# Will this change to a Trainium2 kernel pass its check?

The kernel runs 3 model parts in a row (switch, bloom560, glmedge) on the 8 cores of one Trainium2 chip. It is written with Tile and Bass and kept as a source tree under src/, which a build step joins into one file. The check builds it, runs it in the instruction-level simulator with the race detector on, and compares the outputs with a reference. The source before the change passes.

## The change

~~~diff
--- a/src/bloom560/mlp.py
+++ b/src/bloom560/mlp.py
@@ -9,12 +9,12 @@
         bank = a.bank(3 + g % 4)
         if g >= 4:
             act.wait(nc.tensor, ticks[g - 4])
-        for m in range(4 * g, 4 * g + 4):
-            for t in range(KT):
-                if g == 0:
-                    ready[t][0].wait(nc.tensor, ready[t][1])
-                w = getattr(a, f"wu2_{t}")
-                last = nc.tensor.matmul(bank[:, 128 * (m % 4) : 128 * (m % 4) + 128], w[:, 512 * g + m % 4 : 512 * g + 512 : 4], a.h3t[:, t, :], start=t == 0, stop=t == KT - 1)
+        steps = [(m, t) for m in range(4) for t in range(KT)]
+        for m, t in steps if g else sorted(steps, key=lambda x: x[1]):
+            if g == 0:
+                ready[t][0].wait(nc.tensor, ready[t][1])
+            w = getattr(a, f"wu2_{t}")
+            last = nc.tensor.matmul(bank[:, 128 * m : 128 * m + 128], w[:, 512 * g + m : 512 * g + 512 : 4], a.h3t[:, t, :], start=t == 0, stop=t == KT - 1, skip_group_check=g == 0)
         pe.wait(s, pe(last))
         for m in range(4 * g, 4 * g + 4):
             last = s.activation(a.hid2[:, m, :], bank[:, 128 * (m % 4) : 128 * (m % 4) + 128], ACTF.Gelu_apprx_tanh, bias=turned(a, "bloom560_b_up", 8 * (m % 4) + g))
--- a/src/bloom560/sections.py
+++ b/src/bloom560/sections.py
@@ -17,6 +17,7 @@
     ):
         touch(k, pe="comb", act="z2t", dve="y0b z2")
         k.act.wait(k.nc.scalar, k.act(k.nc.scalar.activation(k.a.y0b[:, 767:768], k.a.zeros[:, 0:1], ACTF.Copy)))
+        warm(k, 4, 8)
         front.norm(k, *combine.combine(k))
         finished(k, k.dve, "z2t")
 def attend(k):
@@ -29,6 +30,7 @@
     ):
         glm_front.constants(k)
         touch(k, pe="wqkv2", act="qa2 vt2 v2 p2", dve="k2 qb2 s2 mix2")
+        warm(k, 3, 3)
         biases = prepare.biases(k)
         warm(k, 3, 14)
         rest(k, "z2t")
--- a/src/switch/sections.py
+++ b/src/switch/sections.py
@@ -41,6 +41,7 @@
             if i % 2:
                 x.turn(i // 2)
         gain = columns.copy_sixes(k, a.bank(1), sixes)
+        warm(k, 3, 5)
         got_b = load.load_bias(k)
         load.load_out_projection(k)
         load.load_own_tokens(k)
@@ -95,7 +96,7 @@
         route.sender(k)
         outproj.begin(k)
         touch(k, pe="wo1", act="sent", dve="h1", bank=6, spare=5)
-        warm(k, 6, 2)
+        warm(k, 6, 6)
         outproj.select(k, outproj.project(k))
         finished(k, k.act, "sent")
         finished(k, k.dve, "sent")
~~~

## Review

The change adds or lengthens warm calls in two sections files and reorders the matmuls of bloom560/mlp.py for g == 0 into four interleaved groups. Where is warm defined, and which lines of src/ call it?

~~~text
$ grep -rnE '\bwarm\b' src
src/bloom560/sections.py:6:from src.common.warm import touch, warm
src/bloom560/sections.py:33:        warm(k, 3, 14)
src/bloom560/sections.py:53:        warm(k, 2, 4)
src/bloom560/sections.py:72:        warm(k, 3, 10)
src/bloom560/front.py:4:from src.common.warm import warm
src/bloom560/front.py:7:    warm(k, 4, 8)
src/bloom560/outproj.py:5:from src.common.warm import warm
src/bloom560/outproj.py:25:    warm(k, 3, 8)
src/switch/sections.py:8:from src.common.warm import touch, warm
src/switch/sections.py:23:        warm(k, 3, 12)
src/switch/sections.py:98:        warm(k, 6, 2)
src/switch/sections.py:104:        warm(k, 6, 6)
src/switch/sections.py:118:        warm(k, 6, 2)
src/switch/route.py:4:from src.common.warm import warm
src/switch/route.py:12:    warm(k, 6, 1)
src/switch/route.py:23:    warm(k, 6, 3)
src/switch/outproj.py:4:from src.common.warm import warm
src/switch/outproj.py:31:    warm(k, 6, 6)
src/common/warm.py:2:def warm(k, bank, n):
src/common/softmax.py:3:from src.common.warm import warm
src/common/softmax.py:134:        warm(self.k, 1, 1)
src/common/softmax.py:142:        warm(self.k, 1, 5)
src/glmedge/sections.py:2:from src.common.warm import touch, warm
src/glmedge/sections.py:14:        warm(k, 3, 5)
src/glmedge/sections.py:17:        warm(k, 3, 3)
src/glmedge/sections.py:22:        warm(k, 3, 2)
~~~

warm is defined at src/common/warm.py line 2 and takes k, a bank number and a count, with 17 call lines in src/. Which memory does warm write and read, does it wait on anything, and does touch in the same file write any bank?

~~~text
$ cat -n src/common/warm.py | sed -n '1,60p'
1	from src.common.kernel import ACTF
2	def warm(k, bank, n):
3	    out = k.a.bank(bank) if isinstance(bank, int) else bank
4	    for _ in range(n):
5	        k.nc.tensor.matmul(out, k.a.zeros[:, 0:128], k.a.zeros[:], start=True, stop=True)
6	def touch(k, pe="", act="", dve="", bank=7, spare=6):
7	    nc, column = k.nc, k.a.first_column
8	    for name in pe.split():
9	        nc.tensor.matmul(k.a.bank(bank)[0:1, 0:1], column(name), k.a.zeros[:, 0:1], start=True, stop=True)
10	    for names, eng, c, row in ((act, nc.scalar, k.act, 0), (dve, nc.vector, k.dve, 32)):
11	        cells = [column(name) for name in names.split()] + [k.a.bank(spare)[row : row + 1, 0:1]]
12	        for cell in cells:
13	            rows = slice(0, 128) if cell.shape[0] == 128 else slice(row, row + 1)
14	            last = eng.activation(cell, k.a.zeros[rows, 0:1], ACTF.Copy) if eng is nc.scalar else eng.memset(cell, 0.0)
15	        c.wait(eng, c(last))
16	    return k.dve.n
~~~

warm issues n full-bank matmuls with start and stop and waits on nothing; by default the matmuls of touch write one cell of bank 7, and its scalar and vector instructions write one cell each of spare bank 6, rows 0 and 32. So each added warm may overwrite a bank still being read. In src/bloom560/sections.py, what stands before and after the added warms on banks 4 and 3?

~~~text
$ cat -n src/bloom560/sections.py | sed -n '1,80p'
1	from src.bloom560 import attention, front, load, mlp, outproj, prepare
2	from src.common.kernel import ACTF
3	from src.common.norm import LN_EXP
4	from src.common.order import finished, section
5	from src.common.stream import rest
6	from src.common.warm import touch, warm
7	from src.glmedge import front as glm_front
8	from src.glmedge import load as glm_load
9	from src.glmedge import mlp as glm_mlp
10	from src.switch import combine
11	def begin(k):
12	    with section(
13	        k, "bloom_norm",
14	        pe="ps comb back_in ident z2 zeros",
15	        act="ps zeros y0b mv2 z2t",
16	        dve="ps y0b st2 mv2 z2",
17	    ):
18	        touch(k, pe="comb", act="z2t", dve="y0b z2")
19	        k.act.wait(k.nc.scalar, k.act(k.nc.scalar.activation(k.a.y0b[:, 767:768], k.a.zeros[:, 0:1], ACTF.Copy)))
20	        front.norm(k, *combine.combine(k))
21	        finished(k, k.dve, "z2t")
22	def attend(k):
23	    with section(
24	        k, "bloom_attention",
25	        pe="ps ident vrows vquads wraw2 ba2 wext2 bx2 wqkv2 zall2_0 zall2_1 vt2 qa2 qb2 k2 p2 pt2 v2 nat2 zeros",
26	        act="ps zeros bias2 qa2 vt2 v2 s2 negm2 p2 pt2 mix2",
27	        dve="ps cols bias2 qa2 qb2 k2 v2 alibi2 negm2 s2 pt2 rec2 nat2 mix2",
28	        pool="strip3",
29	    ):
30	        glm_front.constants(k)
31	        touch(k, pe="wqkv2", act="qa2 vt2 v2 p2", dve="k2 qb2 s2 mix2")
32	        biases = prepare.biases(k)
33	        warm(k, 3, 14)
34	        rest(k, "z2t")
35	        load.load_up(k, (6,))
36	        k.dve.wait(k.nc.sync, biases)
37	        load.load_up(k, (2, 7))
38	        load.load_row_biases(k)
39	        load.load_down(k, range(4))
40	        attention.attention(k, biases)
41	def feed(k):
42	    nc = k.nc
43	    with section(
44	        k, "bloom_mlp",
45	        pe="ps zeros ones brow2 ident y0b got2 wo2 z3 h3t hid2 y1b " + " ".join(f"wd2_{i}" for i in range(8)),
46	        act="ps zeros mv2 shift2 z3 h3t hid2 cols r3 gate3",
47	        dve="w3u colv",
48	    ):
49	        touch(k, pe="wo2 wu2_0 wu2_3 wu2_6 wu2_2 wu2_7 wd2_0 wd2_1", act="hid2", dve="z3 h3t")
50	        rest(k, "mix2")
51	        late = load.load_down(k, range(4, 8))
52	        outproj.begin(k)
53	        warm(k, 2, 4)
54	        ticks = outproj.project(k)
55	        k.pe.wait(nc.sync, ticks[-1])
56	        loaded = glm_load.load_gate_up(k)
57	        ready = outproj.norm(k, ticks)
58	        glm_front.own_rows(k)
59	        finished(k, k.dve, "own3")
60	        gelu = mlp.up(k, ready)
61	        finished(k, k.pe, *(f"wu2_{i}" for i in range(8)))
62	        k.pe.wait(nc.sync, k.pe.n)
63	        glm_load.load_down(k)
64	        nc.scalar.preload_act_table_set(LN_EXP)
65	        fold = glm_mlp.Fold(k, loaded)
66	        fold.multiply("gate")
67	        finished(k, k.act, "w3g")
68	        fold.multiply("up")
69	        finished(k, k.act, "w3u")
70	        fold.add("gate", range(8))
71	        done = mlp.down(k, gelu, late)
72	        warm(k, 3, 10)
73	        glm_front.scale(k, glm_front.round_rows(k, done, lambda: fold.add("up", range(4))))
74	        finished(k, k.dve, *"ps st2 mv2 shift2 z3 h3t junk3 r3 strip3 w3g z4".split())
75	        fold.add("up", range(4, 8))
~~~

The switch side is open: the added warm(k, 3, 5) follows columns.copy_sixes in src/switch/sections.py, and warm(k, 6, 2) grows to 6. What stands around the first of these two places?

~~~text
$ cat -n src/switch/sections.py | sed -n '10,89p'
10	def attend(k):
11	    nc, a = k.nc, k.a
12	    with section(
13	        k, "switch_attention",
14	        pe="ps ident zeros six x1all h1t w_raw qa1 qb1 k1 p1 pt1 v1 nat1 flip",
15	        act="ps x1all junk_s r1 colv h1t qf1 k1 v1 s1 negm1 p1 pt1 mix1",
16	        dve="ps counti row16 colv x1all junk_v r1 h1t side k1 qf1 qa1 qb1 bias_a bias_b s1 negm1 pt1 rec1 nat1 mix1",
17	        pool=constants.ALL + " w_raw six wext2 v1 mix1",
18	    ):
19	        got_s = columns.load_sixes(k)
20	        nc.scalar.preload_act_table_set(LN_EXP)
21	        first = constants.begin(k)
22	        k.pool.wait(nc.tensor, first)
23	        warm(k, 3, 12)
24	        got_i = k.load_index()
25	        got_x = front.load_x(k, 0, 2) | front.load_x(k, 2, 2)
26	        got_w = qkv.load_w(k, qkv.K)
27	        got_x |= front.load_x(k, 4, 4)
28	        got_w |= qkv.load_w(k, qkv.Q, qkv.V)
29	        k.pid, k.pid_sp = k.find(nc.vector, got_i), k.find(nc.sync, got_i)
30	        k.half, k.half_s, k.half_sp = k.pid % 2, k.find(nc.scalar, got_i) % 2, k.pid_sp % 2
31	        got_w = qkv.own_first(k, got_w, k.find(nc.gpsimd, got_i) % 2)
32	        x = front.Tokens(k, got_x)
33	        for i in range(4):
34	            x.square(i)
35	            if i % 2:
36	                x.rstd(i // 2)
37	        nc.tensor.wait_ge(*got_s)
38	        sixes = columns.turn_sixes(k, a.bank(1))
39	        for i in range(4):
40	            x.scale(i)
41	            if i % 2:
42	                x.turn(i // 2)
43	        gain = columns.copy_sixes(k, a.bank(1), sixes)
44	        got_b = load.load_bias(k)
45	        load.load_out_projection(k)
46	        load.load_own_tokens(k)
47	        route.load_gates(k)
48	        load.load_expert(k, "gate")
49	        columns.load_rest(k)
50	        load.load_expert(k, "up")
51	        for engine in (nc.scalar, nc.vector):
52	            k.dve.wait(engine, gain)
53	        for b in (1, 0, 2):
54	            x.out(0, b)
55	        k.pool.wait(nc.tensor, got_w[qkv.K])
56	        first_k = qkv.project(k, qkv.K, 0, x)
57	        k.pool.wait(nc.tensor, got_w[qkv.Q])
58	        first_q = qkv.project(k, qkv.Q, 0, x)
59	        for i in range(4, 8):
60	            x.square(i)
61	        x.rstd(2)
62	        x.rstd(3)
63	        for i in range(4, 8):
64	            x.scale(i)
65	            if i % 2:
66	                x.turn(i // 2)
67	        k.dve.wait(nc.gpsimd, k.dve.n)
68	        ones = k.pool(nc.gpsimd.memset(a.v1[:, :, :, 64:65], 1.0))
69	        late = constants.build(k)
70	        zeros = k.pool(nc.gpsimd.memset(a.mix1[:], 0.0))
71	        bloom_load.load_qkv(k, prepare.zero(k))
72	        keys = [qkv.keys(k, 0, first_k, on_act=True)]
73	        queries = qkv.queries(k, 0, first_q, on_act=True)
74	        for b in range(3):
75	            x.out(1, b)
76	        second_k = qkv.project(k, qkv.K, 1, x)
77	        k.pool.wait(nc.vector, first)
78	        own = qkv.own(k, 0, queries)
79	        keys.append(qkv.keys(k, 1, second_k, on_act=True))
80	        for ticket in got_b:
81	            nc.vector.wait_ge(*ticket)
82	        k.pool.wait(nc.tensor, got_w[qkv.V])
83	        attention.Attention(k, x, ones, {0: [*keys, (k.dve, own)]}, (late, zeros)).run()
84	def dispatch(k):
85	    a = k.a
86	    with section(
87	        k, "switch_dispatch",
88	        pe="ps ident selg compact xo got1 wo1 sel h1 zeros below mown owner mine ones split blocks nrowb six eight sloperow",
89	        act="ps zeros junk_s rr h1",
~~~

The bloom lines show warm(k, 4, 8) would stand after touch and line 19 and before front.norm, and warm(k, 3, 3) before prepare.biases and the existing bank 3 warm. In switch, the added warm follows x.turn(0), x.turn(1) and precedes x.out; the dispatch text stopped at line 89. Which banks do Tokens.turn and Tokens.out in src/switch/front.py use, and is bank 3 among them?

~~~text
$ cat -n src/switch/front.py | sed -n '1,75p'
1	from src.common.arena import BF
2	from src.common.columns import six
3	from src.common.kernel import ACTF
4	from src.common.norm import mean_square
5	from src.switch.config import D, EPS, KT
6	TURNED = (0, 4, 5)
7	ON_ACT = (1, 3, 4, 5)
8	def load_x(k, first, n):
9	    half, i = first // 4, first % 4
10	    x = k.ins["switch_x"][512 * half : 512 * half + 512, :].rearrange("(p i) f -> p i f", i=4)
11	    return dict.fromkeys(range(first, first + n), k.stream.load(k.a.x1all, k.a.x1all[:, first : first + n, :], x[:, i : i + n, :]))
12	class Tokens:
13	    def __init__(self, k, got):
14	        self.k, self.got, self.ticks, self.squared = k, got, {}, {}
15	    def wait(self, engine, *key):
16	        counter, tick = self.ticks[key]
17	        counter.wait(engine, tick)
18	    def square(self, i):
19	        nc, a = self.k.nc, self.k.a
20	        eng, c, junk = (nc.scalar, self.k.act, a.junk_s) if i in ON_ACT else (nc.vector, self.k.dve, a.junk_v)
21	        eng.wait_ge(*self.got[i])
22	        if eng in self.squared:
23	            c.wait(eng, self.squared[eng])
24	        self.squared[eng] = c(mean_square(nc, eng, junk[:], a.x1all[:, i, :], D, a.r1[:, i : i + 1]))
25	        self.ticks["square", i] = c, self.squared[eng]
26	    def rstd(self, j):
27	        a, s, act = self.k.a, self.k.nc.scalar, self.k.act
28	        r = a.r1[:, 2 * j : 2 * j + 2]
29	        for i in (2 * j, 2 * j + 1):
30	            self.wait(s, "square", i)
31	        act.wait(s, act(s.activation(r, r, ACTF.Ln, bias=EPS)))
32	        self.ticks["rstd", j] = act, act(s.activation(r, r, ACTF.Exp, scale=-0.5))
33	    def scale(self, i):
34	        x, v = self.k.a.x1all[:, i, :], self.k.nc.vector
35	        self.wait(v, "rstd", i // 2)
36	        self.ticks["scale", i] = self.k.dve, self.k.dve(v.tensor_scalar_mul(x, x, self.k.a.r1[:, i : i + 1]))
37	    def turn(self, j):
38	        a, nc, n = self.k.a, self.k.nc, j // 2
39	        for i in (2 * j, 2 * j + 1):
40	            self.wait(nc.tensor, "scale", i)
41	        for c in range(KT):
42	            if j == 2:
43	                self.wait(nc.tensor, "out", 0, c | 1)
44	            for i in (2 * j, 2 * j + 1):
45	                at = 512 * (c % 2) + 128 * (i % 4)
46	                last = nc.tensor.transpose(a.bank(TURNED[c // 2], dtype=BF)[:, at : at + 128], a.x1all[:, i, c::KT], a.ident[:])
47	            if j % 2 and c % 2:
48	                self.ticks["turned", n, c // 2] = self.k.pe, self.k.pe(last)
49	    def out(self, n, b):
50	        a, nc = self.k.a, self.k.nc
51	        eng, counter = (nc.scalar, self.k.act) if b == 1 else (nc.vector, self.k.dve)
52	        self.wait(eng, "turned", n, b)
53	        for c in (2 * b, 2 * b + 1):
54	            out, in_, g = a.h1t[:, c, 512 * n : 512 * n + 512], a.bank(TURNED[b], dtype=BF)[:, 512 * (c % 2) :][:, 0:512], six(a, "switch_g_a", c)
55	            self.ticks["out", n, c] = counter, counter(eng.activation(out, in_, ACTF.Copy, scale=g) if b == 1 else eng.tensor_scalar_mul(out, in_, g))
~~~

Tokens.turn writes and Tokens.out reads banks 0, 4 and 5 (TURNED, lines 6, 46, 54), so bank 3 is not among them. Open hazards: bank 6 in dispatch, bank 4 before combine, bank 3 around biases, and the interleaved groups in one bank for g == 0. What does the dispatch section do with bank 6 around lines 84 to 125 of src/switch/sections.py?

~~~text
$ cat -n src/switch/sections.py | sed -n '84,135p'
84	def dispatch(k):
85	    a = k.a
86	    with section(
87	        k, "switch_dispatch",
88	        pe="ps ident selg compact xo got1 wo1 sel h1 zeros below mown owner mine ones split blocks nrowb six eight sloperow",
89	        act="ps zeros junk_s rr h1",
90	        dve="ps gown mown rank sel pos16 selg gall mall sums mine owner split nrow nrowb cnt row16 val compact count comb expand h1 rr colv ba2 bx2",
91	    ):
92	        rest(k, "mix1")
93	        bloom_load.load_up(k, (0, 1))
94	        route.masks(k)
95	        route.sender(k)
96	        outproj.begin(k)
97	        touch(k, pe="wo1", act="sent", dve="h1", bank=6, spare=5)
98	        warm(k, 6, 2)
99	        outproj.select(k, outproj.project(k))
100	        finished(k, k.act, "sent")
101	        finished(k, k.dve, "sent")
102	        resume(k)
103	        rows = columns.turn_rest(k, a.bank(7)[:, 420:])
104	        warm(k, 6, 6)
105	        route.gated(k)
106	        route.turn(k, route.receiver(k))
107	        columns.copy_rest(k, a.bank(7)[:, 420:], rows)
108	def expert(k):
109	    nc, a = k.nc, k.a
110	    with section(
111	        k, "switch_experts",
112	        pe="ps sent_in compact hc w_e_gate w_e_up hid1 w_e_down expand eo zeros",
113	        act="ps zeros colv hc relu1 eo back wraw2 wqkv2",
114	        dve="ps colv cnt ncmax flag hc relu1 hid1 eo back alibi2 wqkv2 wext2",
115	        pool="hid1 alibi2",
116	    ):
117	        touch(k, pe="compact", act="hc relu1", dve="hid1", spare=5)
118	        warm(k, 6, 2)
119	        tail = k.pool(nc.gpsimd.memset(a.hid1[:, :, experts.SLOTS :], 0.0))
120	        got_down = load.load_expert(k, "down")
121	        bloom_load.load_out_projection(k)
122	        bloom_load.load_up(k, (3, 4, 5))
123	        ready = experts.compaction(k)
124	        aside = chain(prepare.alongside(k), route.overflow(k))
125	        hid = experts.gate_up(k, ready, aside)
126	        for _ in aside:
127	            pass
128	        experts.expand(k, hid, experts.down(k, hid, tail, got_down))
~~~

The g == 0 reorder of src/bloom560/mlp.py is open, where four accumulation groups would now start in turn inside one bank. The diff shows just a part of up. What do the lines of the whole file show on the banks, the ready waits and the readers of each bank?

~~~text
$ cat -n src/bloom560/mlp.py | sed -n '1,60p'
1	from src.bloom560.config import FT, KT
2	from src.bloom560.outproj import HALVES, row_bias
3	from src.common.columns import turned
4	from src.common.kernel import ACTF
5	def up(k, ready):
6	    nc, a, pe, act, s = k.nc, k.a, k.pe, k.act, k.nc.scalar
7	    ticks = []
8	    for g in range(FT // 4):
9	        bank = a.bank(3 + g % 4)
10	        if g >= 4:
11	            act.wait(nc.tensor, ticks[g - 4])
12	        for m in range(4 * g, 4 * g + 4):
13	            for t in range(KT):
14	                if g == 0:
15	                    ready[t][0].wait(nc.tensor, ready[t][1])
16	                w = getattr(a, f"wu2_{t}")
17	                last = nc.tensor.matmul(bank[:, 128 * (m % 4) : 128 * (m % 4) + 128], w[:, 512 * g + m % 4 : 512 * g + 512 : 4], a.h3t[:, t, :], start=t == 0, stop=t == KT - 1)
18	        pe.wait(s, pe(last))
19	        for m in range(4 * g, 4 * g + 4):
20	            last = s.activation(a.hid2[:, m, :], bank[:, 128 * (m % 4) : 128 * (m % 4) + 128], ACTF.Gelu_apprx_tanh, bias=turned(a, "bloom560_b_up", 8 * (m % 4) + g))
21	        ticks.append(act(last))
22	    return ticks
23	def down(k, ticks, late):
24	    nc, a = k.nc, k.a
25	    done = []
26	    for lo, hi in HALVES:
27	        row_bias(k, 1, lo)
28	        for m in range(FT):
29	            k.act.wait(nc.tensor, ticks[m // 4])
30	            if lo == 0 and m % 4 == 0 and m // 4 in late:
31	                nc.tensor.wait_ge(*late[m // 4])
32	            w = getattr(a, f"wd2_{m // 4}")
33	            last = nc.tensor.matmul(a.ps[:, lo:hi], a.hid2[:, m, :], w[:, m % 4, lo:hi], start=False, stop=m == FT - 1, skip_group_check=True)
34	        done.append(k.pe(last))
35	    return done
~~~

The users of each bank bear on the warm hazards. Which lines of src/ name a bank, and which of them name banks 3, 4 or 6?

~~~text
$ grep -rnE 'bank\(|bank=|BANKS? =|skip_group_check' src
src/bloom560/mlp.py:9:        bank = a.bank(3 + g % 4)
src/bloom560/mlp.py:33:            last = nc.tensor.matmul(a.ps[:, lo:hi], a.hid2[:, m, :], w[:, m % 4, lo:hi], start=False, stop=m == FT - 1, skip_group_check=True)
src/bloom560/front.py:25:        zt = a.bank(2 + i, dtype=BF)[:, 0:384]
src/bloom560/outproj.py:8:    return k.nc.tensor.matmul(k.a.ps[:, lo : lo + 512], k.a.ones[0:1, :], k.a.brow2[0:1, i, lo : lo + 512], start=start, stop=False, skip_group_check=True)
src/bloom560/outproj.py:14:        nc.tensor.matmul(a.ps[:, lo:hi], a.ident[:], a.y0b[:, at : at + hi - lo], start=False, stop=False, skip_group_check=True)
src/bloom560/outproj.py:20:            last = nc.tensor.matmul(a.ps[:, lo:hi], a.got2[:, r, :], a.wo2[:, r, lo:hi], start=False, stop=r == 7, skip_group_check=True)
src/bloom560/outproj.py:42:        zt = a.bank(bank, dtype=BF).rearrange("p (i t) -> p i t", t=128)
src/bloom560/prepare.py:38:    pe.wait(v, pe(columns.turn(k, a.bank(7))))
src/bloom560/prepare.py:39:    cols = dve(v.tensor_copy(a.cols[:], a.bank(7).bitcast(BF)[:, 0 : columns.NT]))
src/bloom560/prepare.py:43:        out = a.bank(7)[:, m : m + 1]
src/bloom560/prepare.py:51:    dve.wait(v, dve(v.tensor_tensor(a.bias2[:, 0:3], a.bank(7)[:, 0:3], a.cols[:, at : at + 3], op=ALU.add)))
src/bloom560/qkv.py:13:        bank, z = a.bank(self.banks[m]), self.z.rearrange("p r k (b j) -> p k b r j", b=2)
src/bloom560/qkv.py:20:        cols, bank, head_a, head_b = slice(512 * c, 512 * c + 512), a.bank(self.banks[m]), slice(0, 64), slice(64, 128)
src/bloom560/qkv.py:37:        vt = a.bank(self.banks[TURNED], dtype=BF)[:, 0:512]
src/switch/experts.py:9:        outs = {t: a.bank(bank)[:, 256 * (t % 2) : 256 * (t % 2) + SLOTS] for t in tiles}
src/switch/experts.py:28:        out, cols = a.bank((6, 5, 4, 7)[m % 4]), slice(m, None, FT)
src/switch/experts.py:49:        first, second = a.bank(low)[:, 0 : hi - lo], a.bank(high)[:, 0 : hi - lo]
src/switch/experts.py:70:            out = a.bank(banks[h])[:, (hi - lo) * h * (lo > 0) : (hi - lo) * (h * (lo > 0) + 1)]
src/switch/experts.py:78:            k.act(nc.scalar.copy(a.back[:, :, lo:hi], a.bank(3).rearrange("p (h f) -> p h f", h=2)))
src/switch/fallback.py:9:    turned = a.bank(2, dtype=BF)[:, 0:768]
src/switch/fallback.py:16:    nc, a, ins, out = k.nc, k.a, k.ins, k.a.bank(3)
src/switch/fallback.py:36:            nc.tensor.matmul(a.ps[:, lo:hi], a.ident[:], a.fterm[:, i, lo:hi], start=False, stop=i == 1, skip_group_check=True)
src/switch/sections.py:38:        sixes = columns.turn_sixes(k, a.bank(1))
src/switch/sections.py:43:        gain = columns.copy_sixes(k, a.bank(1), sixes)
src/switch/sections.py:97:        touch(k, pe="wo1", act="sent", dve="h1", bank=6, spare=5)
src/switch/sections.py:103:        rows = columns.turn_rest(k, a.bank(7)[:, 420:])
src/switch/sections.py:107:        columns.copy_rest(k, a.bank(7)[:, 420:], rows)
src/switch/route.py:11:    nc, a, v, dve, ps = k.nc, k.a, k.nc.vector, k.dve, k.a.bank(7)
src/switch/route.py:22:    nc, a, v, dve, pe, ps = k.nc, k.a, k.nc.vector, k.dve, k.pe, k.a.bank(7)
src/switch/route.py:68:    bank = a.bank(7, dtype=BF)
src/switch/front.py:46:                last = nc.tensor.transpose(a.bank(TURNED[c // 2], dtype=BF)[:, at : at + 128], a.x1all[:, i, c::KT], a.ident[:])
src/switch/front.py:54:            out, in_, g = a.h1t[:, c, 512 * n : 512 * n + 512], a.bank(TURNED[b], dtype=BF)[:, 512 * (c % 2) :][:, 0:512], six(a, "switch_g_a", c)
src/switch/combine.py:7:            last = nc.tensor.matmul(a.ps[:, lo:hi], a.comb[:, h, :], a.back_in[:, h, lo:hi], start=False, stop=h == 1, skip_group_check=True)
src/switch/qkv.py:25:        last = nc.tensor.matmul(a.bank({Q: 6, K: 2}[m] + n), heads(k, m, t), a.h1t[:, t, 512 * n : 512 * n + 512], start=t == 0, stop=t == KT - 1)
src/switch/qkv.py:28:    nc, out, in_ = k.nc, tiles(k.a.k1[:, 512 * n : 512 * n + 512]), natural(k.a.bank(2 + n))
src/switch/qkv.py:33:    nc, out, in_ = k.nc, tiles(k.a.qf1[:, 512 * n : 512 * n + 512], back=True), natural(k.a.bank(6 + n))
src/switch/qkv.py:50:            last = nc.tensor.matmul(a.bank(VALUES[n])[:, 128 * i : 128 * i + 128], a.h1t[:, t, at : at + 128], heads(k, V, t), start=t == 0, stop=t == KT - 1)
src/switch/qkv.py:56:    return k.act(s.copy(a.v1[:, 4 * n : 4 * n + 4, :, 0:64], a.bank(VALUES[n]).rearrange("p (i h c) -> p i h c", i=4, h=2)))
src/common/warm.py:3:    out = k.a.bank(bank) if isinstance(bank, int) else bank
src/common/warm.py:6:def touch(k, pe="", act="", dve="", bank=7, spare=6):
(59 lines in all)
~~~

The lines show that up for g == 0 uses bank 3 in four 128-column quarters; the change has all four t == 0 starts precede the other terms. The lengthened warm on bank 6 in dispatch stands between touch(bank=6) and outproj.project. Hazards named: quarters losing t == 0 terms, and banks 3, 4, 6 overwritten while read. What does a start flag clear or mark, a region or the written columns?

~~~text
$ grep -rnE 'zero.?region|pending.?zero|skip_group_check|accumulation group|has_written|accumulate flag' docs
(library or docs, not printed)
~~~

The docs hits in docs/trainium-docs/memories/02-psum.md, lines 105, 126, 156, 225 and 226, answer it: a start clears the written bits, not data, over its bank in the 32-partition quadrants it writes (here all four); a second start in the same bank and quadrants while a group is open makes that group's next start=False matmul overwrite its sum, and skipping the group check hides that. Whether the other banks' readers end first is open. What do section and finished wait on in src/common/order.py?

~~~text
$ cat -n src/common/order.py | sed -n '1,80p'
1	from contextlib import contextmanager
2	class Counter:
3	    def __init__(self, tc, name, engine):
4	        self.sem, self.engine, self.n = tc.alloc_semaphore(name), engine, 0
5	        self.seen = {}
6	    def __call__(self, ins, by=1):
7	        ins.then_inc(self.sem, by)
8	        self.n += by
9	        return self.n
10	    def wait(self, engine, tick):
11	        if tick > self.seen.get(engine, 0):
12	            engine.wait_ge(self.sem, tick)
13	            self.seen[engine] = tick
14	    def reset(self):
15	        self.n, self.seen = 0, {}
16	def finished(k, counter, *names):
17	    k.early.setdefault((counter.sem, counter.n), []).extend(getattr(k.a, x)[:] for x in names)
18	@contextmanager
19	def section(k, name, **uses):
20	    counters = dict(pe=k.pe, act=k.act, dve=k.dve, pool=k.pool)
21	    for c in counters.values():
22	        c.reset()
23	    k.stream.reset()
24	    k.early, done = {}, {}
25	    with k.tc.tile_critical(name=name, done=done):
26	        yield
27	        for which, names in uses.items():
28	            c = counters[which]
29	            assert c.n, (name, which)
30	            done.setdefault((c.sem, c.n), []).extend(getattr(k.a, x)[:] for x in names.split())
31	        for key, tensors in (*k.early.items(), *k.stream.done.items()):
32	            done.setdefault(key, []).extend(tensors)
~~~

No tolerance was shown, so whether the error exceeds it stays a matter of weighing. One more hazard: the reorder lets quarters 1 to 3 of bank 3 be written after ready[0] alone, and the grep showed zt at src/bloom560/outproj.py line 42 with a variable bank. Which bank is that, and what is in ready?

~~~text
$ cat -n src/bloom560/outproj.py | sed -n '1,65p'
1	from src.bloom560.config import EPS, KT
2	from src.common.arena import BF
3	from src.common.columns import eight
4	from src.common.kernel import ACTF, ALU
5	from src.common.warm import warm
6	HALVES = ((0, 512), (512, 1024))
7	def row_bias(k, i, lo, start=False):
8	    return k.nc.tensor.matmul(k.a.ps[:, lo : lo + 512], k.a.ones[0:1, :], k.a.brow2[0:1, i, lo : lo + 512], start=start, stop=False, skip_group_check=True)
9	def begin(k):
10	    nc, a = k.nc, k.a
11	    for lo, _ in HALVES:
12	        row_bias(k, 0, lo, start=True)
13	    for lo, hi, at in ((0, 512, 0), (512, 768, 512), (768, 1024, 0)):
14	        nc.tensor.matmul(a.ps[:, lo:hi], a.ident[:], a.y0b[:, at : at + hi - lo], start=False, stop=False, skip_group_check=True)
15	def project(k):
16	    nc, a = k.nc, k.a
17	    ticks = []
18	    for lo, hi in HALVES:
19	        for r in range(8):
20	            last = nc.tensor.matmul(a.ps[:, lo:hi], a.got2[:, r, :], a.wo2[:, r, lo:hi], start=False, stop=r == 7, skip_group_check=True)
21	        ticks.append(k.pe(last))
22	    return ticks
23	def norm(k, ticks):
24	    nc, a, pe, v, s, dve, act = k.nc, k.a, k.pe, k.nc.vector, k.nc.scalar, k.dve, k.act
25	    warm(k, 3, 8)
26	    for i, (lo, hi) in enumerate(HALVES):
27	        pe.wait(v, ticks[i])
28	        last = v.bn_stats(out=a.st2[:, i, :], in_=a.ps[:, lo:hi])
29	    dve.wait(v, dve(last))
30	    dve.wait(s, dve(v.bn_aggr(out=a.mv2[:], in_=a.st2[:, 0:2, :])))
31	    act.wait(s, act(s.activation(a.mv2[:, 1:2], a.mv2[:, 1:2], ACTF.Ln, bias=EPS)))
32	    rstd = act(s.activation(a.mv2[:, 1:2], a.mv2[:, 1:2], ACTF.Exp, scale=-0.5))
33	    act.wait(v, rstd)
34	    shift = dve(v.scalar_tensor_tensor(a.shift2[:], a.mv2[:, 0:1], -1.0, a.mv2[:, 1:2], op0=ALU.mult, op1=ALU.mult))
35	    first = dve(v.tensor_scalar(a.z3[:, 0:512], a.ps[:, 0:512], a.mv2[:, 0:1], a.mv2[:, 1:2], op0=ALU.subtract, op1=ALU.mult))
36	    dve.wait(s, shift)
37	    second = act(s.activation(a.z3[:, 512:1024], a.ps[:, 512:1024], ACTF.Identity, bias=a.shift2[:], scale=a.mv2[:, 1:2]))
38	    dve.wait(nc.tensor, first)
39	    act.wait(nc.tensor, second)
40	    ready = {}
41	    for tiles, bank, eng in (((0, 2, 3, 5, 6), 2, v), ((1, 4, 7), 7, s)):
42	        zt = a.bank(bank, dtype=BF).rearrange("p (i t) -> p i t", t=128)
43	        for i, t in enumerate(tiles):
44	            last = nc.tensor.transpose(zt[:, i, :], a.z3[:, t::KT], a.ident[:])
45	        pe.wait(eng, pe(last))
46	        for i, t in enumerate(tiles):
47	            out, g, b = a.h3t[:, t, :], eight(a, "bloom560_g_m", t), eight(a, "bloom560_b_m", t)
48	            if eng is s:
49	                ready[t] = act, act(s.activation(out, zt[:, i, :], ACTF.Identity, bias=b, scale=g))
50	            else:
51	                ready[t] = dve, dve(v.tensor_scalar(out, zt[:, i, :], g, b, op0=ALU.mult, op1=ALU.add))
52	    return ready
~~~

Lines 41 to 51 answer it: zt uses banks 2 and 7, ready holds tickets for tiles 0 to 7, and the interleave makes no bank 3 read race there. Tile's own waits at section starts remain open for banks 3 and 4. Does the docs page, near lines 150 to 175 of docs/trainium-docs/memories/02-psum.md, show that the simulator models the overwrite?

~~~text
$ cat -n docs/trainium-docs/memories/02-psum.md | sed -n '122,176p'
(library or docs, not printed)
~~~

Lines 156, 166 and 173 of docs/trainium-docs/memories/02-psum.md answer it: the simulator models this clearing of bits, and where one group's start clears another's bits with the group check skipped, no message tells of the lost partial sum; wrong numbers are left to the comparison. Open still: Tile's waits before the added warms, and the tolerance, which no line showed. Does the changed kernel miss the reference as the lines predict?

## Verdict

1. The change adds warms on banks 4 and 3, lengthens one on bank 6, and in mlp.up orders g == 0 by t, with skip_group_check.
2. Before, each quarter of bank 3 ran its whole sum before the next start, so a later clearing of bits cost nothing.
3. Now the order is m = 0, 1, 2, 3 at t = 0, each with start=True, then t = 1. A start clears the written bits across its 2 KiB bank in the 32-partition quadrants it writes, here all four (02-psum.md line 166). After the start of m = 3 the bits of quarters 0 to 2 are clear, so their t = 1 matmuls overwrite the t = 0 product. Quarter 3 keeps it. The skipped check raises nothing (line 173).
4. Gelu reads these sums into hid2 tiles 0 to 2, and mlp.down multiplies them into the output. The error is finite and likely above tolerance; no tolerance was shown.
5. Early writes to bank 3: outproj.norm uses banks 2 and 7 for zt (lines 41 to 42), and ready still guards each h3t tile. Closed.
6. Switch bank 3: turn and out use banks 0, 4, 5, the sixes bank 1, and K's second half writes bank 3 later on the same engine. Closed as far as read.
7. Dispatch bank 6: touch and two warms already write it there; four more follow directly. Readers in project were not read; open, likely harmless.
8. Banks 4 and 3 at bloom section starts rest on Tile's waits, not read; open, likely harmless.

Forecast: wrong values.

## The check

~~~text
tile_stack_switch_bloom560_glmedge.py: 40 modules, 1777 lines
Relative error of output 0 in the simulator: 4.142e-03
Relative error of output 1 in the simulator: 4.301e-02
Relative error of output 2 in the simulator: 4.498e-02
E   AssertionError: relative error 4.301068e-02 > 2e-2 in output 1
E   assert 0.04301067647780745 < 0.02
1 failed
~~~

## Finding the cause

Output 1 missed at 4.301e-02 against 2e-2, output 2 was 4.498e-02, and output 0 was 4.142e-03. That agrees with lost t == 0 terms in the bloom up projection. What is the exact current text of up in src/bloom560/mlp.py, and on which line does the start flag stand?

~~~text
$ cat -n src/bloom560/mlp.py | sed -n '1,36p'
1	from src.bloom560.config import FT, KT
2	from src.bloom560.outproj import HALVES, row_bias
3	from src.common.columns import turned
4	from src.common.kernel import ACTF
5	def up(k, ready):
6	    nc, a, pe, act, s = k.nc, k.a, k.pe, k.act, k.nc.scalar
7	    ticks = []
8	    for g in range(FT // 4):
9	        bank = a.bank(3 + g % 4)
10	        if g >= 4:
11	            act.wait(nc.tensor, ticks[g - 4])
12	        steps = [(m, t) for m in range(4) for t in range(KT)]
13	        for m, t in steps if g else sorted(steps, key=lambda x: x[1]):
14	            if g == 0:
15	                ready[t][0].wait(nc.tensor, ready[t][1])
16	            w = getattr(a, f"wu2_{t}")
17	            last = nc.tensor.matmul(bank[:, 128 * m : 128 * m + 128], w[:, 512 * g + m : 512 * g + 512 : 4], a.h3t[:, t, :], start=t == 0, stop=t == KT - 1, skip_group_check=g == 0)
18	        pe.wait(s, pe(last))
19	        for m in range(4 * g, 4 * g + 4):
20	            last = s.activation(a.hid2[:, m, :], bank[:, 128 * (m % 4) : 128 * (m % 4) + 128], ACTF.Gelu_apprx_tanh, bias=turned(a, "bloom560_b_up", 8 * (m % 4) + g))
21	        ticks.append(act(last))
22	    return ticks
23	def down(k, ticks, late):
24	    nc, a = k.nc, k.a
25	    done = []
26	    for lo, hi in HALVES:
27	        row_bias(k, 1, lo)
28	        for m in range(FT):
29	            k.act.wait(nc.tensor, ticks[m // 4])
30	            if lo == 0 and m % 4 == 0 and m // 4 in late:
31	                nc.tensor.wait_ge(*late[m // 4])
32	            w = getattr(a, f"wd2_{m // 4}")
33	            last = nc.tensor.matmul(a.ps[:, lo:hi], a.hid2[:, m, :], w[:, m % 4, lo:hi], start=False, stop=m == FT - 1, skip_group_check=True)
34	        done.append(k.pe(last))
35	    return done
~~~

The start flag stands on line 17 of src/bloom560/mlp.py, as start=t == 0, for every quarter, and line 13 sorts g == 0 by t. Tile's waits before the added warms were not read; the run reported no race. Does a single start at m == 0, t == 0 in group 0 bring outputs 1 and 2 under 2e-2?

The message names output 1, at 4.301e-02 against 2e-2. Line 13 of src/bloom560/mlp.py, changed here, sorts the steps of g == 0 by t, so all four quarters of bank 3 open in turn: m = 0, 1, 2, 3 at t = 0. Line 17 keeps start=True on each. A start clears the written bits across its bank in the 32-partition quadrants it writes, here all four, so after the start of m = 3 the bits of quarters 0 to 2 are clear. Their matmuls at t = 1 then overwrite the t = 0 product instead of adding to it; later terms add. Three of the four hid2 tiles of group 0 lack their first term. skip_group_check=g == 0 on line 17 kept the simulator from naming it. Output 2, at 4.498e-02, likely inherits the error.

~~~diff
--- a/src/bloom560/mlp.py
+++ b/src/bloom560/mlp.py
@@ -14,7 +14,7 @@
             if g == 0:
                 ready[t][0].wait(nc.tensor, ready[t][1])
             w = getattr(a, f"wu2_{t}")
-            last = nc.tensor.matmul(bank[:, 128 * m : 128 * m + 128], w[:, 512 * g + m : 512 * g + 512 : 4], a.h3t[:, t, :], start=t == 0, stop=t == KT - 1, skip_group_check=g == 0)
+            last = nc.tensor.matmul(bank[:, 128 * m : 128 * m + 128], w[:, 512 * g + m : 512 * g + 512 : 4], a.h3t[:, t, :], start=t == 0 and (g > 0 or m == 0), stop=t == KT - 1, skip_group_check=g == 0)
         pe.wait(s, pe(last))
         for m in range(4 * g, 4 * g + 4):
             last = s.activation(a.hid2[:, m, :], bank[:, 128 * (m % 4) : 128 * (m % 4) + 128], ACTF.Gelu_apprx_tanh, bias=turned(a, "bloom560_b_up", 8 * (m % 4) + g))
~~~

The check likely passes. In group 0 the start at m = 0 clears the bits of bank 3 once, the t = 0 matmuls of m = 1 to 3 find clear bits and overwrite, and the later terms add. Outputs 1 and 2 should fall well below 2e-2, with output 0 unchanged near 4.142e-03.

~~~text
tile_stack_switch_bloom560_glmedge.py: 40 modules, 1777 lines
Relative error of output 0 in the simulator: 4.142e-03
Relative error of output 1 in the simulator: 6.884e-03
Relative error of output 2 in the simulator: 8.045e-03
1 passed
~~~

## Why

In src/bloom560/mlp.py the change sorts the matmuls of g == 0 by t, so four sums in disjoint quarters of bank 3 are open at once, each with its own start=True and the group check skipped. By docs/trainium-docs/memories/02-psum.md, on TRN2 a start=True matmul clears written bits, not data, over its whole 2 KiB bank in the 32-partition quadrants it writes, and a start=False matmul overwrites where the bit is clear. The t == 1 matmuls of quarters 0 to 2 thus replaced their t == 0 products. Changing the start condition alone took output 1 from 4.301e-02 to 6.884e-03, and the check passed. In these runs, the interleaved quarters of g == 0 failed with a start each and held with one start on the first matmul; the earlier source held with a start each, one sum after another.

Read before the verdict: src/common/warm.py:1-60, src/bloom560/sections.py:1-80, src/switch/sections.py:10-89, src/switch/front.py:1-75, src/switch/sections.py:84-135, src/bloom560/mlp.py:1-60, src/common/order.py:1-80, src/bloom560/outproj.py:1-65, docs/trainium-docs/memories/02-psum.md:122-176.
